# Will this change to a Trainium2 kernel pass its check?

The kernel runs 3 model parts in a row (fastc, vitl, phimoe) on the 8 cores of one Trainium2 chip. It is written with Tile and Bass and kept as a source tree under src/, which a build step joins into one file. The check builds it, runs it in the instruction-level simulator with the race detector on, and compares the outputs with a reference. The source before the change passes.

## The change

~~~diff
--- a/src/fastc/qkv.py
+++ b/src/fastc/qkv.py
@@ -37,7 +37,7 @@
             sent[g, i] = dve.did(nc.vector.tensor_tensor(out, by_head(f.straight[:, i, :]), by_head(f.turned[:, i, :]), ALU.add))
         for g in range(GROUPS):
             turner.flip(lambda k: s.xn[g][:, 128 * k : 128 * k + 128], 4)
-            keep_warm(m, 2 if g else 5, 4)
+            keep_warm(m, 2 if g else 5, 4 if g else 3)
             hT = turner.scaled(f.hT[:, g, :, :], 4, lambda k: f.cols("g_a", k), lambda k: f.cols("b_a", k), alone=g == 0)
             project(g, 0, hT)
             project(g, 1, hT)
--- a/src/vitl/enter.py
+++ b/src/vitl/enter.py
@@ -1,7 +1,7 @@
 from src.common.consts import add_row
 from src.common.engines import Banks, section
 from src.common.names import ACT, ALU
-from src.common.warm import keep_warm, stay_warm
+from src.common.warm import keep_warm
 def blocks(t, part):
     return t[:, 64:1024].rearrange("p (r g t) -> p r g t", g=2, t=80)[:, :, part, :]
 def order_tokens(m, v, part):
@@ -33,10 +33,9 @@
     nc, pe, act, dve = m.nc, m.pe, m.act, m.dve
     with section(m, "vl_enter_0") as done:
         act.did(nc.scalar.activation(out=v.rinv[:, 0:1], in_=m.const.half[:, 0:1], func=ACT.Exp))
-        keep_warm(m, 4)
+        keep_warm(m, 8)
         order_tokens(m, v, 0)
         queries_keys(m, v, 0)
-        stay_warm(m, 11, dve.now())
         done.pe = [v.c_all[0], v.folded, m.const.ident, m.const.pick, m.arena.pairs[0], m.arena.pairs[1]]
         done.act = [v.rinv, m.const.half, v.kT, v.bias, m.arena.pairs[1]]
         done.dve = [v.qT, v.bias, m.arena.pairs[0]]
@@ -44,7 +43,7 @@
     with section(m, "vl_enter_1") as done:
         ready = order_tokens(m, v, 1)
         queries_keys(m, v, 1)
-        banks = Banks(m, (6, 7))
+        banks = Banks(m, (6, 7, 0, 2))
         pe.wait(ready)
         for pair in range(4):
             b = banks.take()
@@ -53,13 +52,13 @@
                 add_row(m, ps, v.bv2[:, :], 0, 128)
                 for k in range(4):
                     last = nc.tensor.matmul(ps, lhsT=v.c[:, k, first : first + 128], rhs=v.folded[:, k, 256:384], start=False, stop=k == 3)
-            line = act if b == 6 else dve
+            line = act if pair == 3 else dve
             line.wait(pe.did(last))
             src = m.arena.bank(b)[:, 0:256].rearrange("p (a c) -> p a c", c=64)
             out = v.V[:, 2 * pair : 2 * pair + 2, :, :].rearrange("p t h c -> p (t h) c")[:, :, 0:64]
             banks.give(b, line.did(nc.scalar.copy(out=out, in_=src) if line is act else nc.vector.tensor_copy(out=out, in_=src)))
         done.pe = [v.c_all[1], v.c, v.folded, v.bv2, m.const.pick, *m.arena.pairs]
-        done.act = [v.kT, v.V, v.bias, *m.arena.pairs[1:]]
-        done.dve = [v.qT, v.V, v.bias, m.arena.pairs[0], m.arena.pairs[2], m.arena.pairs[3]]
+        done.act = [v.kT, v.V, v.bias, m.arena.pairs[1], m.arena.pairs[2]]
+        done.dve = [v.qT, v.V, v.bias, *m.arena.pairs]
         done.pool = [v.c_all[1], v.c]
 
~~~

## Review

The change widens the bank rotation in src/vitl/enter.py, drops a stay_warm and raises a keep_warm count there, and alters the third argument of a keep_warm in src/fastc/qkv.py. Which instructions in src/vitl/enter.py use banks 0 and 2 before the new Banks(m, (6, 7, 0, 2)) loop?

~~~text
$ cat -n src/vitl/enter.py | sed -n '1,70p'
1	from src.common.consts import add_row
2	from src.common.engines import Banks, section
3	from src.common.names import ACT, ALU
4	from src.common.warm import keep_warm, stay_warm
5	def blocks(t, part):
6	    return t[:, 64:1024].rearrange("p (r g t) -> p r g t", g=2, t=80)[:, :, part, :]
7	def order_tokens(m, v, part):
8	    pool, g = m.pool, m.nc.gpsimd
9	    if part:
10	        pool.did(g.tensor_copy(out=v.c[:, :, 0:64], in_=v.c_all[1][:, 1, :, 16:80]))
11	    for k in range(4):
12	        t = pool.did(g.tensor_copy(out=blocks(v.c[:, k, :], part), in_=v.c_all[part][:, 2:8, k, :]))
13	    return t
14	def queries_keys(m, v, part):
15	    nc, pe, act, dve = m.nc, m.pe, m.act, m.dve
16	    def emit(ps, first, cores, skip, to):
17	        for j, (line, out) in enumerate(((dve, v.qT), (act, v.kT))):
18	            rhs = v.c_all[part][:, first : first + cores, :, skip:80]
19	            for k in range(4):
20	                t = nc.tensor.matmul(ps[j], lhsT=v.folded[:, k, 128 * j : 128 * j + 128], rhs=rhs[:, :, k, :], start=k == 0, stop=k == 3)
21	            line.wait(pe.did(t))
22	            for h in range(2):
23	                p = slice(64 * h, 64 * h + 64)
24	                src, dst = ps[j][p, :].rearrange("p (r t) -> p r t", r=cores), to(out[0:64, h, :])
25	                if j:
26	                    act.did(nc.scalar.activation(out=dst, in_=src, func=ACT.Identity, bias=v.bias[p, j : j + 1]))
27	                else:
28	                    dve.did(nc.vector.tensor_scalar(dst, src, v.bias[p, j : j + 1], None, ALU.add))
29	    emit([m.arena.bank(part)[:, 0:480], m.arena.bank(2 + part)[:, 0:480]], 2, 6, 0, lambda t: blocks(t, part))
30	    if part:
31	        emit([m.arena.bank(4)[:, 0:64], m.arena.bank(5)[:, 0:64]], 1, 1, 16, lambda t: t[:, 0:64].rearrange("p (r t) -> p r t", r=1))
32	def enter(m, v):
33	    nc, pe, act, dve = m.nc, m.pe, m.act, m.dve
34	    with section(m, "vl_enter_0") as done:
35	        act.did(nc.scalar.activation(out=v.rinv[:, 0:1], in_=m.const.half[:, 0:1], func=ACT.Exp))
36	        keep_warm(m, 4)
37	        order_tokens(m, v, 0)
38	        queries_keys(m, v, 0)
39	        stay_warm(m, 11, dve.now())
40	        done.pe = [v.c_all[0], v.folded, m.const.ident, m.const.pick, m.arena.pairs[0], m.arena.pairs[1]]
41	        done.act = [v.rinv, m.const.half, v.kT, v.bias, m.arena.pairs[1]]
42	        done.dve = [v.qT, v.bias, m.arena.pairs[0]]
43	        done.pool = [v.c_all[0], v.c]
44	    with section(m, "vl_enter_1") as done:
45	        ready = order_tokens(m, v, 1)
46	        queries_keys(m, v, 1)
47	        banks = Banks(m, (6, 7))
48	        pe.wait(ready)
49	        for pair in range(4):
50	            b = banks.take()
51	            for t in range(2):
52	                ps, first = m.arena.bank(b)[:, 128 * t : 128 * t + 128], 128 * (2 * pair + t)
53	                add_row(m, ps, v.bv2[:, :], 0, 128)
54	                for k in range(4):
55	                    last = nc.tensor.matmul(ps, lhsT=v.c[:, k, first : first + 128], rhs=v.folded[:, k, 256:384], start=False, stop=k == 3)
56	            line = act if b == 6 else dve
57	            line.wait(pe.did(last))
58	            src = m.arena.bank(b)[:, 0:256].rearrange("p (a c) -> p a c", c=64)
59	            out = v.V[:, 2 * pair : 2 * pair + 2, :, :].rearrange("p t h c -> p (t h) c")[:, :, 0:64]
60	            banks.give(b, line.did(nc.scalar.copy(out=out, in_=src) if line is act else nc.vector.tensor_copy(out=out, in_=src)))
61	        done.pe = [v.c_all[1], v.c, v.folded, v.bv2, m.const.pick, *m.arena.pairs]
62	        done.act = [v.kT, v.V, v.bias, *m.arena.pairs[1:]]
63	        done.dve = [v.qT, v.V, v.bias, m.arena.pairs[0], m.arena.pairs[2], m.arena.pairs[3]]
64	        done.pool = [v.c_all[1], v.c]
~~~

Lines 29 to 47 show section vl_enter_0 using banks 0 and 2 (DVE reads bank 0, ACT reads bank 2), and the new rotation returns to them in vl_enter_1. Where are section, Banks, keep_warm, stay_warm and arena pairs defined and used in src/?

~~~text
$ grep -rnE 'def section|class Banks|def keep_warm|def stay_warm|keep_warm\(|stay_warm\(|Banks\(|pairs\b' src
src/vitl/mlp.py:33:        keep_warm(m, 11)
src/vitl/mlp.py:38:        keep_warm(m, 3)
src/vitl/mlp.py:39:        done.pe = [v.mix_got, m.const.ident, m.const.pick, v.b_o, v.mixT, v.wo, *s.xn, m.arena.pairs[0], m.arena.pairs[2], m.arena.pairs[3]]
src/vitl/mlp.py:40:        done.act = [v.mixT, v.hT, v.cols.cols, m.arena.pairs[3]]
src/vitl/mlp.py:41:        done.dve = [v.mixT, v.hT, v.cols.cols, v.x, v.xr, *s.own(), *s.xn, m.arena.pairs[2], m.arena.pairs[3]]
src/vitl/mlp.py:47:        banks, hid = Banks(m, (0, 1, 2, 3)), []
src/vitl/mlp.py:70:        done.pe = [v.up[3], *v.down, v.hT, v.hid, *s.xn, m.const.ident, *m.arena.pairs]
src/vitl/mlp.py:71:        done.act = [v.hid, v.rinv, m.const.half, v.cols.cols, h.cT, m.arena.pairs[0], m.arena.pairs[1], m.arena.pairs[3]]
src/vitl/mlp.py:72:        done.dve = [v.y1, v.xb, h.cT, *s.own(), *s.xn, m.arena.pairs[2], m.arena.pairs[3]]
src/vitl/fold.py:30:        done.act += [v.cols.cols, self.m.arena.pairs[2]]
src/vitl/fold.py:35:        done.pe = [v.raw, v.ba16, v.bv, m.const.pick, m.arena.pairs[1]]
src/vitl/fold.py:36:        done.dve = [v.bias, v.bv2, v.cols.cols, m.arena.pairs[1]]
src/vitl/enter.py:36:        keep_warm(m, 4)
src/vitl/enter.py:39:        stay_warm(m, 11, dve.now())
src/vitl/enter.py:40:        done.pe = [v.c_all[0], v.folded, m.const.ident, m.const.pick, m.arena.pairs[0], m.arena.pairs[1]]
src/vitl/enter.py:41:        done.act = [v.rinv, m.const.half, v.kT, v.bias, m.arena.pairs[1]]
src/vitl/enter.py:42:        done.dve = [v.qT, v.bias, m.arena.pairs[0]]
src/vitl/enter.py:47:        banks = Banks(m, (6, 7))
src/vitl/enter.py:61:        done.pe = [v.c_all[1], v.c, v.folded, v.bv2, m.const.pick, *m.arena.pairs]
src/vitl/enter.py:62:        done.act = [v.kT, v.V, v.bias, *m.arena.pairs[1:]]
src/vitl/enter.py:63:        done.dve = [v.qT, v.V, v.bias, m.arena.pairs[0], m.arena.pairs[2], m.arena.pairs[3]]
src/vitl/attend.py:29:        stay_warm(m, 8, a.pair_free[0])
src/vitl/attend.py:31:        done.pe = [v.qT, v.kT, v.V, m.const.tops, m.const.minus, m.const.ident, m.const.pick, *v.PT, *m.arena.pairs]
src/vitl/attend.py:32:        done.act = [v.qT, v.rinv, m.const.half, *v.PT, *m.arena.pairs[2:]]
src/vitl/attend.py:33:        done.dve = [m.const.tops, v.rinv, v.mix_send, m.arena.pairs[0], m.arena.pairs[1], m.arena.pairs[3]]
src/common/warm.py:4:def stay_warm(m, n, free=None):
src/common/warm.py:6:    keep_warm(m, n - 1)
src/common/warm.py:8:def keep_warm(m, n, bank=0):
src/common/arena.py:9:        self.pairs = [nc.alloc_psum_tensor(f"banks{2 * i}{2 * i + 1}", [128, 2, BANK], F32) for i in range(4)]
src/common/arena.py:23:        return self.pairs[i // 2][:, i % 2, :]
src/common/engines.py:26:def section(m, name):
src/common/engines.py:42:class Banks:
src/common/attention.py:9:        self.ring, self.norm = Banks(m, (4, 5, 6)), None
src/common/attention.py:19:        ps = self.m.arena.pairs[p][:, :, :].rearrange("p b c -> p (b c)")
src/common/norms.py:66:            self.done.at(self.free[i], m.arena.pairs[3], self.home)
src/common/norms.py:82:            self.done.at(ticks[-1], m.arena.pairs[3], self.home)
src/common/norms.py:83:        self.done.at(self.flipped[1], m.arena.pairs[3])
src/phimoe/leave.py:9:        keep_warm(m, 9, 1)
src/phimoe/leave.py:21:        done.pe = [h.mixT, h.wo, m.const.ident, m.const.pick, m.arena.pairs[0]]
src/phimoe/leave.py:22:        done.dve = [h.mix_all, h.mixT, h.y1_all, h.y2, m.arena.pairs[0]]
(80 lines in all)
~~~

Definitions lie in src/common/warm.py line 4 on, src/common/engines.py lines 26 and 42, and src/common/arena.py line 9. How do section, done lists, Banks take and give, wait and did count and wait?

~~~text
$ cat -n src/common/engines.py | sed -n '1,70p'
1	from contextlib import contextmanager
2	class Line:
3	    def __init__(self, sem, engine):
4	        self.engine, self.sem, self.n, self.seen = engine, sem, 0, {}
5	    def did(self, ins):
6	        ins.then_inc(self.sem, 1)
7	        self.n += 1
8	        return self, self.n
9	    def wait(self, *ticks):
10	        for tick in ticks:
11	            if tick is None:
12	                continue
13	            line, n = tick
14	            if self.seen.get(line, 0) < n:
15	                self.engine.wait_ge(line.sem, n)
16	                self.seen[line] = n
17	    def now(self):
18	        return self, self.n
19	class Done:
20	    def __init__(self):
21	        self.pe, self.act, self.dve, self.pool, self.more = [], [], [], [], {}
22	    def at(self, tick, *tensors):
23	        line, n = tick
24	        self.more.setdefault((line.sem, n), []).extend(tensors)
25	@contextmanager
26	def section(m, name):
27	    lines = {"pe": m.pe, "act": m.act, "dve": m.dve, "pool": m.pool}
28	    for line in lines.values():
29	        line.n, line.seen = 0, {}
30	    done, table = Done(), {}
31	    with m.tc.tile_critical(name=name, done=table):
32	        yield done
33	        for key, line in lines.items():
34	            tensors = getattr(done, key)
35	            assert line.n > 0 or not tensors, (name, key)
36	            if line.n:
37	                table.setdefault((line.sem, line.n), []).extend(whole(t) for t in tensors)
38	        for key, tensors in done.more.items():
39	            table.setdefault(key, []).extend(whole(t) for t in tensors)
40	def whole(t):
41	    return t[(slice(None),) * len(t.shape)]
42	class Banks:
43	    def __init__(self, m, banks):
44	        self.m, self.banks, self.turn, self.free = m, banks, 0, {}
45	    def take(self):
46	        b = self.banks[self.turn % len(self.banks)]
47	        self.turn += 1
48	        self.m.pe.wait(self.free.get(b))
49	        return b
50	    def give(self, b, tick):
51	        self.free[b] = tick
~~~

Banks.take has no wait on a bank's first turn, so banks 0 and 2 rely on the border between sections; counts restart at zero in src/common/engines.py lines 28 and 29. In src/common/warm.py keep_warm has a third argument named bank. Which bank and bytes does keep_warm write, and what does stay_warm wait for?

~~~text
$ cat -n src/common/warm.py | sed -n '1,30p'
1	def idle_matmul(m, out):
2	    pick = m.const.pick[:, :, :].rearrange("p j c -> p (j c)")
3	    return m.nc.tensor.matmul(out, lhsT=m.const.ident[:, :], rhs=pick[:, 0:512], start=True, stop=True)
4	def stay_warm(m, n, free=None):
5	    m.pe.wait(free)
6	    keep_warm(m, n - 1)
7	    m.pe.did(idle_matmul(m, m.arena.bank(0)))
8	def keep_warm(m, n, bank=0):
9	    for _ in range(n):
10	        idle_matmul(m, m.arena.bank(bank))
~~~

keep_warm overwrites 512 columns of its chosen bank with start=True, and stay_warm waits on the given tick and increments the PE line. In src/fastc/qkv.py, which banks hold live data when keep_warm moves to bank 3 for g equal to 0?

~~~text
$ cat -n src/fastc/qkv.py | sed -n '1,75p'
1	from src.common.consts import add_row
2	from src.common.engines import section
3	from src.common.exchange import swap
4	from src.common.names import ACT, ALU
5	from src.common.norms import Turner, in_turn
6	from src.common.warm import keep_warm
7	from src.fastc.config import GROUPS, HALO, OWN, OWN_ROWS, ROWS
8	from src.fastc.ffn import add_bias
9	HALF = OWN // 2
10	def queries_keys(m, f):
11	    nc, pe, act, dve, s = m.nc, m.pe, m.act, m.dve, f.norm
12	    first = f.late.n - 8
13	    with section(m, "queries_keys") as done:
14	        turner, raw_in, rot_in, sent = Turner(m, done, f.hT, ROWS), {}, {}, {}
15	        def project(g, i, hT):
16	            pe.wait(raw_in.get((g - 1, i)))
17	            for a in range(4):
18	                ps = m.arena.bank(i)[:, a * HALF : (a + 1) * HALF]
19	                for n, k in enumerate(in_turn(4, g == 0)):
20	                    pe.wait(hT[k])
21	                    nc.tensor.matmul(ps, lhsT=f.wqk[:, k, 4 * i + a, :, :].rearrange("p c e -> p (c e)"), rhs=f.hT[:, g, k, OWN_ROWS[g]], start=n == 0, stop=False)
22	                last = add_bias(m, ps, f.late.rows, first + 4 * i + a, HALF)
23	            act.wait(pe.did(last), rot_in.get((g - 1, i)))
24	            raw_in[g, i] = act.did(nc.scalar.copy(out=f.raw[:, i, :], in_=m.arena.bank(i)[:, 0 : 4 * HALF]))
25	        def rotate(g, i):
26	            ps, heads = m.arena.bank(2 + i)[:, 0 : 4 * HALF], [128, 4, HALF]
27	            pe.wait(raw_in[g, i], rot_in.get((g - 1, i)))
28	            turned = pe.did(nc.tensor.matmul(ps, lhsT=f.rot[:, :], rhs=f.raw[:, i, :], start=True, stop=True))
29	            cos, sin = (f.trigT[:, c, HALF * g : HALF * g + HALF].unsqueeze(1).to_broadcast(heads) for c in range(2))
30	            by_head = lambda t: t.rearrange("p (a t) -> p a t", a=4)
31	            dve.wait(raw_in[g, i])
32	            straight = dve.did(nc.vector.tensor_tensor(by_head(f.straight[:, i, :]), by_head(f.raw[:, i, :]), cos, ALU.mult))
33	            dve.wait(turned)
34	            rot_in[g, i] = dve.did(nc.vector.tensor_tensor(by_head(f.turned[:, i, :]), by_head(ps), sin, ALU.mult))
35	            dve.wait(straight, rot_in[g, i])
36	            out = f.qk[:, 4 * i : 4 * i + 4, HALF * g : HALF * g + HALF]
37	            sent[g, i] = dve.did(nc.vector.tensor_tensor(out, by_head(f.straight[:, i, :]), by_head(f.turned[:, i, :]), ALU.add))
38	        for g in range(GROUPS):
39	            turner.flip(lambda k: s.xn[g][:, 128 * k : 128 * k + 128], 4)
40	            keep_warm(m, 2 if g else 5, 4)
41	            hT = turner.scaled(f.hT[:, g, :, :], 4, lambda k: f.cols("g_a", k), lambda k: f.cols("b_a", k), alone=g == 0)
42	            project(g, 0, hT)
43	            project(g, 1, hT)
44	            rotate(g, 0)
45	            rotate(g, 1)
46	        done.pe = [*s.xn, f.late.rows, m.const.ident, m.const.pick, f.hT, f.wqk, f.rot, f.raw, *m.arena.pairs[0:3]]
47	        done.act = [f.raw, f.late.cols, m.arena.pairs[0]]
48	        done.dve = [f.late.cols, f.trigT, f.raw, f.straight, f.turned, f.qk, m.arena.pairs[1]]
49	def values(m, f):
50	    nc, pe, act = m.nc, m.pe, m.act
51	    with section(m, "values") as done:
52	        for g in range(GROUPS):
53	            ps = m.arena.bank(4 + g)[0:HALF, :]
54	            add_row(m, ps, *f.row("b_v"), HALF)
55	            for k in range(4):
56	                last = nc.tensor.matmul(ps, lhsT=f.hT[:, g, k, OWN_ROWS[g]], rhs=f.wv[:, k, :], start=False, stop=k == 3)
57	            act.wait(pe.did(last))
58	            act.did(nc.scalar.copy(out=f.v[g][:, :, :].rearrange("p s c -> p (s c)"), in_=ps))
59	        act.did(nc.scalar.activation(out=f.rinv[:, 1:2], in_=m.const.half[0:84, 0:1], func=ACT.Exp))
60	        done.pe = [m.const.pick, f.rows, f.hT, f.wv, m.arena.pairs[2]]
61	        done.act = [*f.v, f.rinv, m.const.half, m.arena.pairs[2]]
62	def to_heads(f):
63	    return (swap(f.qT[0:64, HALO : HALO + 1280].rearrange("p (r t) -> p r t", t=OWN), f.qk[0:64, :, :], "R p S t -> S p R t"),
64	            swap(f.kT[0:64, :].rearrange("p (r t) -> p r t", t=OWN), f.qk[64:128, :, :], "R p S t -> S p R t"))
65	def values_to_heads(f):
66	    return (swap(f.V[0:HALF, 0:8, 0:64], f.v[0][:, :, :], "R p S c -> S p R c"),
67	            swap(f.V[HALF:128, 0:8, 0:64], f.v[1][0:48, :, :], "R p S c -> S p R c"),
68	            swap(f.V[:, 8:10, 0:64], f.v[1][48:HALF, :, :], "R (j p) S c -> S (R p) j c", p=16))
~~~

In queries_keys bank 3 is written later by rotate at src/fastc/qkv.py lines 26 to 28 on PE, after keep_warm. Which pages in docs describe tile_critical with a done table and its entry waits?

~~~text
$ grep -rnE 'tile_critical|done=' docs
(library or docs, not printed)
~~~

The docs grep pointed to the critical-sections part of docs/trainium-docs/programming-models/02-tile.md, lines 118 to 160. What do those lines promise about entry waits and ordering?

~~~text
$ cat -n docs/trainium-docs/programming-models/02-tile.md | sed -n '116,170p'
(library or docs, not printed)
~~~

The page states that, with done, where an instruction of the body uses a tensor Tile has it wait for the work that came before on that tensor, that later code which depends on what the body does with a tile in the table waits for the value given for that tile, that listed values count from the section's entry, and that order among the body's own instructions is left to the kernel. Where does src/ call enter, queries_keys, values and the sections around them?

~~~text
$ grep -rnE 'enter\(|queries_keys\(|values\(|attend\(|fold|attention\(|leave\(|section\(m|section\(self' src
src/vitl/mlp.py:24:    with section(m, "vl_project") as done:
src/vitl/mlp.py:45:    with section(m, "vl_mlp") as done:
src/vitl/state.py:35:        self.raw, self.folded = (stream.place(n, 6, b, k, 384) for n, b, k in (("vl_raw", 0, 8), ("vl_folded", 6144, 4)))
src/vitl/state.py:49:        with section(m, "vl_load_late") as done:
src/vitl/fold.py:14:            t = dve.did(nc.vector.scalar_tensor_tensor(v.folded[:, k, :], v.raw[:, 4 + k, :], c("g_a", 4 + k), v.low[:, :], ALU.mult, ALU.add))
src/vitl/fold.py:31:        done.dve += [v.low, v.raw, v.folded, v.cols.cols, v.ba16, v.qT, v.kT, v.V, v.bv2, v.b_o]
src/vitl/fold.py:32:def fold_bias_now(m, v):
src/vitl/fold.py:33:    with section(m, "fold_bias") as done:
src/vitl/fold.py:34:        fold_bias(m, v)
src/vitl/fold.py:37:def fold_bias(m, v):
src/vitl/enter.py:14:def queries_keys(m, v, part):
src/vitl/enter.py:20:                t = nc.tensor.matmul(ps[j], lhsT=v.folded[:, k, 128 * j : 128 * j + 128], rhs=rhs[:, :, k, :], start=k == 0, stop=k == 3)
src/vitl/enter.py:32:def enter(m, v):
src/vitl/enter.py:34:    with section(m, "vl_enter_0") as done:
src/vitl/enter.py:38:        queries_keys(m, v, 0)
src/vitl/enter.py:40:        done.pe = [v.c_all[0], v.folded, m.const.ident, m.const.pick, m.arena.pairs[0], m.arena.pairs[1]]
src/vitl/enter.py:44:    with section(m, "vl_enter_1") as done:
src/vitl/enter.py:46:        queries_keys(m, v, 1)
src/vitl/enter.py:55:                    last = nc.tensor.matmul(ps, lhsT=v.c[:, k, first : first + 128], rhs=v.folded[:, k, 256:384], start=False, stop=k == 3)
src/vitl/enter.py:61:        done.pe = [v.c_all[1], v.c, v.folded, v.bv2, m.const.pick, *m.arena.pairs]
src/vitl/attend.py:25:def attend(m, v):
src/vitl/attend.py:26:    with section(m, "vl_attend") as done:
src/schedule.py:20:from src.vitl.fold import Fold, fold_bias_now
src/schedule.py:27:        queries_keys(m, f)
src/schedule.py:30:        values(m, f)
src/schedule.py:34:        fc_attend.attend(m, f)
src/schedule.py:45:        fold_bias_now(m, v)
src/schedule.py:49:    enter(m, v)
src/schedule.py:55:        vl_attend.attend(m, v)
src/schedule.py:68:        ph_attend.attend(m, h)
src/schedule.py:73:        leave(m, h)
src/common/engines.py:26:def section(m, name):
src/common/engines.py:28:    for line in lines.values():
src/common/stream.py:19:        with section(self.m, "load") as done:
src/common/stream.py:22:            next(iter(done.more.values())).extend(behind)
src/common/attention.py:15:        assert all(next(rest, None) is None for rest in self.left.values())
src/phimoe/leave.py:6:def leave(m, h):
src/phimoe/leave.py:8:    with section(m, "ph_leave") as done:
src/phimoe/prepare.py:22:    with section(m, "ph_prepare") as done:
src/phimoe/attend.py:54:def attend(m, h):
(60 lines in all)
~~~

What runs before and after enter and queries_keys in src/schedule.py?

~~~text
$ cat -n src/schedule.py | sed -n '1,80p'
1	from src.common.exchange import aside, in_written_order, opened
2	from src.common.names import BF16
3	from src.common.stream import Stream, hold
4	from src.fastc import attend as fc_attend
5	from src.fastc.conv import conv
6	from src.fastc.config import EPS
7	from src.fastc.ffn import ffn, then_norm
8	from src.fastc.final import second_group, then_out, to_next, to_rows, turn_out
9	from src.fastc.qkv import queries_keys, to_heads, values, values_to_heads
10	from src.fastc.start import Meanwhile, load_small, start
11	from src.fastc.state import Fastc
12	from src.phimoe import attend as ph_attend
13	from src.phimoe.leave import leave, mix_to_all, y2_to_all
14	from src.phimoe.prepare import prepare
15	from src.phimoe.qkv import last_rows
16	from src.phimoe.qkv import to_rows as y1_to_rows
17	from src.phimoe.state import Phimoe
18	from src.vitl import attend as vl_attend
19	from src.vitl.enter import enter
20	from src.vitl.fold import Fold, fold_bias_now
21	from src.vitl.mlp import mlp, project
22	from src.vitl.state import Vitl
23	def fastc(m, f, v, h, stream):
24	    start(m, f, stream)
25	    ffn(m, f, f.xin, "f1", f.f1up, f.f1down, Meanwhile(m, f), then_norm(m, f, EPS), 3)
26	    with opened(m, [f.qT[0:64, :], f.kT[0:64, :]], 2) as cc:
27	        queries_keys(m, f)
28	        cc.send(*to_heads(f))
29	    with opened(m, [f.V[:, :, 0:64]], 3, "values") as cc:
30	        values(m, f)
31	        cc.send(*values_to_heads(f))
32	    stream.start(4, 5, 6, behind=(f.kT, f.V))
33	    with opened(m, [f.mix_got[0:84, :, :]], 1) as cc:
34	        fc_attend.attend(m, f)
35	        cc.send(fc_attend.to_owners(f))
36	    load_small(m, f, v, h)
37	    stream.start(7, 8, 9, behind=(f.mix_got,))
38	    with opened(m, [c[:, :, :, :] for c in v.c_all], 2) as cc:
39	        conv(m, f)
40	        stream.start(10, 11)
41	        ffn(m, f, f.x, "f2", f.f2up, f.f2down, Fold(m, v), then_out(m, f), 5, now=(0,))
42	        turn_out(m, f, 0)
43	        cc.send(to_next(f, v, 0))
44	        second_group(m, f)
45	        fold_bias_now(m, v)
46	        turn_out(m, f, 1)
47	        cc.send(to_next(f, v, 1))
48	def vitl(m, f, v, h, stream, y0_all):
49	    enter(m, v)
50	    stream.start(12, 13, behind=v.c_all)
51	    aside(m, (), *to_rows(f, y0_all))
52	    stream.start(14)
53	    v.load_late(m, y0_all)
54	    with opened(m, [v.mix_got[:, :, :]], 1) as cc:
55	        vl_attend.attend(m, v)
56	        cc.send(vl_attend.to_owners(v))
57	    m.nc.sync.dma_start(out=m.outs[0][:, :], in_=y0_all[:, :])
58	    project(m, v)
59	    with opened(m, [h.c_all[:, :, :]], 1) as cc:
60	        stream.start(15, behind=(v.mix_got,))
61	        mlp(m, v, h)
62	        cc.send(last_rows(h))
63	    stream.start(16, 17)
64	def phimoe(m, v, h):
65	    aside(m, (), y1_to_rows(v, h))
66	    prepare(m, h)
67	    with opened(m, [h.mix_all[:, :, :]], 1) as cc:
68	        ph_attend.attend(m, h)
69	        cc.send(mix_to_all(h))
70	    hold(m, (h.mix_all,))
71	    m.nc.sync.dma_start(out=m.outs[1][:, :].rearrange("(r p) f -> p r f", p=128), in_=h.y1_all[:, :, :])
72	    with opened(m, [h.y2_all[h.norm.p, :]], 1) as cc:
73	        leave(m, h)
74	        cc.send(y2_to_all(h))
75	    m.nc.sync.dma_start(out=m.outs[2][:, :], in_=h.y2_all[h.norm.p, :])
76	def run(m):
77	    y0_all = m.nc.dram_tensor("y0_all", [1280, 512], BF16)
78	    stream = Stream(m)
79	    f, v, h = Fastc(m, stream), Vitl(m, stream), Phimoe(m, stream)
80	    m.arena.check()
~~~

The reading of src/schedule.py sets the order of sections, with ffn preceding queries_keys. Which readers of bank 3 does ffn have, and where does it release pairs[1]?

~~~text
$ cat -n src/fastc/ffn.py | sed -n '1,75p'
1	from src.common.consts import add_row
2	from src.common.engines import Banks, section
3	from src.common.names import ACT, ALU
4	from src.common.norms import Turner, in_turn
5	from src.common.warm import keep_warm
6	from src.fastc.config import GROUPS, HIDDEN, ROWS
7	def add_bias(m, out, rows, r, n):
8	    return m.nc.tensor.matmul(out, lhsT=rows[:, :], rhs=m.const.ident[:, r : r + 1].to_broadcast([128, n]), start=False, stop=True)
9	def up_tiles(m, f, up, tag, hT, banks):
10	    nc, pe, act, ticks = m.nc, m.pe, m.act, []
11	    for t in range(16):
12	        b, w, c = banks.take(), up[t * len(up) // 16], t * 128 % (HIDDEN // len(up))
13	        ps = m.arena.bank(b)[:, 0 : GROUPS * ROWS].rearrange("p (g t) -> p g t", g=GROUPS)
14	        for i, k in enumerate(in_turn(4)):
15	            pe.wait(hT[0][k], hT[1][k])
16	            last = nc.tensor.matmul(ps, lhsT=w[:, k, c : c + 128], rhs=f.hT[:, :, k, :], start=i == 0, stop=i == 3)
17	        act.wait(pe.did(last))
18	        ticks.append(act.did(nc.scalar.activation(out=f.hid[:, :, t, :], in_=ps, func=ACT.Silu, bias=f.cols(f"b_{tag}up", t))))
19	        banks.give(b, ticks[t])
20	    return ticks
21	def ffn(m, f, x, tag, up, down, meanwhile, tail, warm, now=(0, 1)):
22	    nc, pe, act, s = m.nc, m.pe, m.act, f.norm
23	    rows, columns = 16 // len(down), f.early if tag == "f1" else f.late
24	    row, at = f.row("b_" + tag + "down")
25	    with section(m, "ffn_" + tag) as done:
26	        meanwhile.before()
27	        turner, hT = Turner(m, done, f.hT, ROWS), []
28	        for g in range(GROUPS):
29	            turner.flip(lambda k: s.xn[g][:, 128 * k : 128 * k + 128], 4)
30	            done.at(pe.now(), s.xn[g])
31	            keep_warm(m, 3 if g else warm, 3)
32	            hT.append(turner.scaled(f.hT[:, g, :, :], 4, lambda k: f.cols("g_" + tag, k), lambda k: f.cols("b_" + tag, k), alone=g == 0))
33	        meanwhile.emit()
34	        hid = up_tiles(m, f, up, tag, hT, Banks(m, (0, 1, 2, 3)))
35	        meanwhile.later(hid[1])
36	        done.at(pe.now(), f.hT, m.arena.pairs[0], m.arena.pairs[1])
37	        done.at(act.now(), m.arena.pairs[0], m.arena.pairs[1])
38	        for g in range(GROUPS):
39	            ps = m.arena.bank(4 + g)[0:ROWS, :]
40	            add_row(m, ps, row, at, ROWS)
41	            for k in range(16):
42	                pe.wait(hid[k])
43	                last = nc.tensor.matmul(ps, lhsT=f.hid[:, g, k, :], rhs=down[k // rows][:, k % rows, :], start=False, stop=k == 15)
44	            made = pe.did(last)
45	            if g in now:
46	                join(m, f, done, x, g, made, tail)
47	            if g == 0:
48	                meanwhile.between()
49	        meanwhile.end()
50	        done.pe += [*up, *down, f.rows, m.const.ident, m.const.pick, f.hid, m.arena.pairs[2]]
51	        done.act += [columns.cols, f.hid]
52	        done.dve += [f.x, *s.own(), columns.cols]
53	        done.pool += [s.rstd, s.mv, m.const.half]
54	        meanwhile.last(done)
55	def join(m, f, done, x, g, made, tail):
56	    m.dve.wait(made)
57	    t = m.dve.did(m.nc.vector.scalar_tensor_tensor(f.x[:, g, :], m.arena.bank(4 + g)[0:ROWS, :], 0.5, x[:, g, :], ALU.mult, ALU.add))
58	    done.at(t, m.arena.pairs[2], x.tensor if hasattr(x, "tensor") else x)
59	    tail(done, g, t)
60	def then_norm(m, f, eps):
61	    def tail(done, g, tick):
62	        done.at(f.norm.norm(m, g, f.x[:, g, :], eps, tick), f.norm.xn[g])
63	    return tail
~~~

ffn lists pairs[0] and pairs[1] at src/fastc/ffn.py lines 36 and 37, and the last reader of banks 2 and 3 before line 37 is ACT in up_tiles. src/fastc/start.py defines Meanwhile, which runs inside that ffn section. Does any part of Meanwhile touch bank 2 or 3, or add done entries that cover them?

~~~text
$ cat -n src/fastc/start.py | sed -n '52,116p'
52	        for t in (*(x[:, :] for x in f.norm.xn), f.mix_got[:, :, :]):
53	            m.pool.did(nc.gpsimd.memset(t, 0.0))
54	        done.pool = [*m.const.all(), f.norm.mv, f.mix_got]
55	        for x in f.norm.xn:
56	            done.at(m.pool.now(), x)
57	    with section(m, "first_norm") as done:
58	        keep_warm(m, 11)
59	        pe.did(nc.tensor.matmul(m.arena.bank(0)[:, 0:128], lhsT=m.const.ident[:, :], rhs=m.const.ident[:, :], start=True, stop=True))
60	        act.did(nc.scalar.activation(out=f.rinv[:, 0:1], in_=m.const.half[0:ROWS, 0:1], func=ACT.Silu))
61	        for g, t in enumerate(f.norm.norm_both(m, [lambda g=g: (f.xin[:, g, :], None) for g in range(GROUPS)], EPS)):
62	            done.at(t, f.norm.xn[g])
63	        done.pe = [m.const.ident, m.const.pick, m.arena.pairs[0]]
64	        done.act = [m.const.half, f.rinv]
65	        done.dve = [f.xin, *f.norm.own()]
66	        done.pool = [m.const.half, f.norm.mv, f.norm.rstd]
67	class Meanwhile:
68	    def __init__(self, m, f):
69	        self.m, self.f = m, f
70	    def before(self):
71	        m, f = self.m, self.f
72	        ticks = [c.turn(m, bank, scaled) for c, bank, scaled in ((f.early, 5, ()), (f.taps, 4, (("taps", 0, 36, 0.5),)))]
73	        m.act.wait(ticks[0])
74	        m.dve.wait(ticks[1])
75	    def emit(self):
76	        m, f, nc, dve = self.m, self.f, self.m.nc, self.m.dve
77	        for k in range(4):
78	            for j in range(TAPS):
79	                dve.did(nc.vector.tensor_scalar(f.diag[:, k, j, :], m.const.ident[:, :], f.taps("taps", 4 * j + k), None, ALU.mult))
80	        zero = [dve.did(nc.vector.memset(t, 0.0)) for t in (f.rot[:, :], f.qT[:, :], f.kT[:, :])][-1]
81	        dve.wait(zero)
82	        dve.did(nc.vector.memset(f.kT[64:65, :], 1.0))
83	        dve.did(nc.vector.memset(f.V[:, :, 64:65], 1.0))
84	        for a in (0, 64):
85	            dve.did(nc.vector.tensor_copy(out=f.rot[a : a + 32, a + 32 : a + 64], in_=m.const.ident[a : a + 32, a : a + 32]))
86	            dve.did(nc.vector.tensor_copy(out=f.rot[a + 32 : a + 64, a : a + 32], in_=m.const.minus[a + 32 : a + 64, a + 32 : a + 64]))
87	        self.made = dve.now()
88	    def later(self, tick):
89	        m, f, nc, act = self.m, self.f, self.m.nc, self.m.act
90	        for j in range(2):
91	            for g in range(2):
92	                self.trig = act.did(nc.scalar.copy(out=f.trig[:, j, g, :, :], in_=f.angles[:, j, g, :].unsqueeze(1).to_broadcast([80, 4, 32])))
93	    def between(self):
94	        m, f = self.m, self.f
95	        for c, w in enumerate((f.wq, f.wk)):
96	            self.wqk = m.dve.did(m.nc.vector.tensor_copy(out=f.wqk[:, :, :, c, :], in_=w[:, :, :].rearrange("p k (h c) -> p k h c", c=64)))
97	    def end(self):
98	        m, f, nc, pe, act = self.m, self.f, self.m.nc, self.m.pe, self.m.act
99	        act.wait(f.late.turn(m, 0, line=act))
100	        c = f.late.at["b_pw1"] + 4
101	        act.did(nc.scalar.mul(f.late.cols[:, c : c + 4], f.late.cols[:, c : c + 4], 0.5))
102	        pe.wait(self.trig)
103	        for j in range(2):
104	            ps = m.arena.bank16(1)[:, j * OWN : (j + 1) * OWN]
105	            for g in range(2):
106	                last = nc.tensor.transpose(ps[:, g * 80 : g * 80 + 80], f.trig[:, j, g, :, :].rearrange("p c n -> p (c n)"), m.const.ident[0:80, 0:80])
107	        act.wait(pe.did(last))
108	        act.did(nc.scalar.copy(out=f.trigT[:, :, :].rearrange("p j t -> p (j t)"), in_=m.arena.bank16(1)[:, 0 : 2 * OWN]))
109	    def last(self, done):
110	        f, m = self.f, self.m
111	        done.pe += [f.early.rows, f.taps.rows, f.late.rows, f.trig]
112	        done.at(self.wqk, f.wqk, f.wq, f.wk)
113	        done.act += [f.trig, f.angles, f.late.cols, f.trigT, m.arena.pairs[0]]
114	        done.at(self.made, f.diag, f.taps.cols, m.const.ident, m.const.minus, f.rot, f.qT, f.kT, f.V)
~~~

Meanwhile uses bank 1 at src/fastc/start.py line 104, and lines 72 and 99 set the banks of turn to 5, 4 and 0. The name dropped from the import of src/vitl/enter.py is unused.

## Verdict

1. The change gives vl_enter_1 four banks (6, 7, 0, 2), puts three of four V copies on DVE (pairs 0 to 2) and the last on ACT, drops stay_warm from vl_enter_0 and moves one keep_warm from bank 4 to bank 3.
2. Reuse inside vl_enter_1: before, banks.give guarded the second turns. Now four pairs take four banks once. queries_keys with part 1 uses banks 1, 3, 4 and 5 (enter.py lines 29 and 31), so banks 0 and 2 are free of it.
3. Across the border, DVE reads bank 0 and ACT bank 2 in vl_enter_0. done.dve lists pairs[0] and done.act pairs[1] at their last counts; Tile makes the later PE writes wait for them.
4. Without stay_warm, the last counted PE matmul is the kT one, behind every keep_warm matmul, so the PE entries stay true.
5. Release: ACT reads banks 3, 5 and 2 (pairs 1, 2); DVE reads 1, 4, 6, 7 and 0 (pairs 0, 2, 3). The new lists cover these; the extra pairs[1] for DVE is harmless. Both list v.V for vl_attend.
6. Bank 3 in queries_keys: rotate overwrites it later on PE with start=True (qkv.py lines 26 to 28). Its earlier reader, ACT in up_tiles, is listed at ffn.py line 37; PE lists pairs[0:3].
7. The weightiest risk is step 3, and the listed ticks close it. No new wait forms a cycle.

Forecast: passes.

## The check

~~~text
tile_stack_fastc_vitl_phimoe.py: 36 modules, 1640 lines
Relative error of output 0 in the simulator: 3.694e-03
Relative error of output 1 in the simulator: 4.542e-03
Relative error of output 2 in the simulator: 5.460e-03
1 passed
~~~

## What the pass rests on

The run passed with all three outputs near 0.4 to 0.5 percent error, so the border between vl_enter_0 and vl_enter_1 held. Do the docs say whether the race detector compares recorded order through semaphores or actual times of the accesses?

~~~text
$ grep -rnE 'race.detect|RaceCondition|happens.before|vector.clock' docs
(library or docs, not printed)
~~~

The docs grep is to show how the detector orders accesses. Which lines of the passed src/vitl/enter.py now hold the done lists of vl_enter_0 and the four-bank loop, so that a patch can copy them whole?

~~~text
$ cat -n src/vitl/enter.py | sed -n '32,64p'
32	def enter(m, v):
33	    nc, pe, act, dve = m.nc, m.pe, m.act, m.dve
34	    with section(m, "vl_enter_0") as done:
35	        act.did(nc.scalar.activation(out=v.rinv[:, 0:1], in_=m.const.half[:, 0:1], func=ACT.Exp))
36	        keep_warm(m, 8)
37	        order_tokens(m, v, 0)
38	        queries_keys(m, v, 0)
39	        done.pe = [v.c_all[0], v.folded, m.const.ident, m.const.pick, m.arena.pairs[0], m.arena.pairs[1]]
40	        done.act = [v.rinv, m.const.half, v.kT, v.bias, m.arena.pairs[1]]
41	        done.dve = [v.qT, v.bias, m.arena.pairs[0]]
42	        done.pool = [v.c_all[0], v.c]
43	    with section(m, "vl_enter_1") as done:
44	        ready = order_tokens(m, v, 1)
45	        queries_keys(m, v, 1)
46	        banks = Banks(m, (6, 7, 0, 2))
47	        pe.wait(ready)
48	        for pair in range(4):
49	            b = banks.take()
50	            for t in range(2):
51	                ps, first = m.arena.bank(b)[:, 128 * t : 128 * t + 128], 128 * (2 * pair + t)
52	                add_row(m, ps, v.bv2[:, :], 0, 128)
53	                for k in range(4):
54	                    last = nc.tensor.matmul(ps, lhsT=v.c[:, k, first : first + 128], rhs=v.folded[:, k, 256:384], start=False, stop=k == 3)
55	            line = act if pair == 3 else dve
56	            line.wait(pe.did(last))
57	            src = m.arena.bank(b)[:, 0:256].rearrange("p (a c) -> p a c", c=64)
58	            out = v.V[:, 2 * pair : 2 * pair + 2, :, :].rearrange("p t h c -> p (t h) c")[:, :, 0:64]
59	            banks.give(b, line.did(nc.scalar.copy(out=out, in_=src) if line is act else nc.vector.tensor_copy(out=out, in_=src)))
60	        done.pe = [v.c_all[1], v.c, v.folded, v.bv2, m.const.pick, *m.arena.pairs]
61	        done.act = [v.kT, v.V, v.bias, m.arena.pairs[1], m.arena.pairs[2]]
62	        done.dve = [v.qT, v.V, v.bias, *m.arena.pairs]
63	        done.pool = [v.c_all[1], v.c]
~~~

The docs/trainium-docs/memories/02-psum.md match says that the simulator's race detector raises PsumBankConflict when two engines access the same 32-partition quadrant of one bank with no order between them; lines 39 to 42 hold the done lists. If ACT no longer lists pairs[1], does any other order still hold the PE write of bank 2 in vl_enter_1 behind the ACT reads?

The entry m.arena.pairs[1] in done.act of vl_enter_0 (src/vitl/enter.py line 40) tells Tile that bank 2 is free only when ACT has read the kT products. Banks.take adds no wait on a first turn. Without the entry, pairs[1] counts as finished at the PE value, so the fourth V pair overwrites bank 2 with nothing ordering it behind the two ACT reads: a data race is likely.

~~~diff
--- a/src/vitl/enter.py
+++ b/src/vitl/enter.py
@@ -37,7 +37,7 @@
         order_tokens(m, v, 0)
         queries_keys(m, v, 0)
         done.pe = [v.c_all[0], v.folded, m.const.ident, m.const.pick, m.arena.pairs[0], m.arena.pairs[1]]
-        done.act = [v.rinv, m.const.half, v.kT, v.bias, m.arena.pairs[1]]
+        done.act = [v.rinv, m.const.half, v.kT, v.bias]
         done.dve = [v.qT, v.bias, m.arena.pairs[0]]
         done.pool = [v.c_all[0], v.c]
     with section(m, "vl_enter_1") as done:
~~~

PsumBankConflict: the race detector reports an unordered pair on PSUM tensor banks23, the ACT activation reading bank 2 at line 26 of src/vitl/enter.py against the PE matmul of add_row for the fourth V pair.

~~~text
tile_stack_fastc_vitl_phimoe.py: 36 modules, 1640 lines
E   concourse.bass_interp.WorkerRaceCondition: Worker process crashed during simulation: 1 (exit code 1), 2 (exit code 1), 3 (exit code 1), 4 (exit code 1), 5 (exit code 1), 6 (exit code 1), 7 (exit code 1), 8 (exit code 1)
E   Worker 1 raised bass_rust.PsumBankConflict: PSUM bank conflict (core 0): PE WRITE(banks23) and the earlier Activation READ(banks23) both use PSUM bank 2, partitions 0-31, and nothing orders them: the earlier instruction is Activation instruction #143 and engine PE is only synchronized with Activation instructions through #141. Two engines may not access one 2048-byte PSUM bank within the same 32-partition quadrant at the same time, reads included and whether or not their bytes overlap (here partitions 0-63 on Activation and 0-127 on PE): the bank is one single-ported RAM per partition and the hardware does not arbitrate. On trn2 the NEFF runs to completion and NRT reports TRAINIUM_NC_ERROR_TYPE_PSUM_COLLISION (NRT_EXEC_COMPLETED_WITH_ERR, code 1004), a colliding read can return corrupted data and a colliding Activation or DVE write is mostly dropped; measured for every pairing of a PE write, an Activation read or write and a DVE read or write in one block, clean across quadrants and across banks. Order the two with a semaphore wait, or put them on different banks. (neuron-cc's sc
E   Prior Instruction I-2234 : ACT Activation wait:S[did_pe]>=171 out=[dt.bfloat16@timed_kernel/vl_kT_177_set+64:[[2048, 64], [160, 6], [1, 80]]] in=[dt.float32@banks23_set:[[1024, 64], [1, 480]], dt.float32@timed_kernel/vl_bias_169_set+1:[[2, 64], [1, 1]], 1, 0] func=ActivationFunctionType.Identity  update:S[did_act]++1 layer=timed_kernel
E   Current Instruction I-2312 :  PE Matmult out=[dt.float32@banks23_set:[[1024, 128], [1, 128]]] in=[dt.bfloat16@timed_kernel/vl_bv2_171_set:[[128, 128], [1, 128]], dt.bfloat16@timed_kernel/pick_96_set:[[672, 128], [1, 128]]] start_tensor_calc=True stop_tensor_calc=False tile_size=(128, 128) tile_position=(0, 0)  layer=timed_kernel
E   Prior READ AP: PhysicalAccessPattern(ap=[[1024, 64], [1, 480]], offset=0, dtype=dt.float32, dynamic_ap_info=None, memref='banks23', memsetref='banks23_set', shape_register=None, bass_ap=None)
E   Current WRITE AP: PhysicalAccessPattern(ap=[[1024, 128], [1, 128]], offset=0, dtype=dt.float32, dynamic_ap_info=None, memref='banks23', memsetref='banks23_set', shape_register=None, bass_ap=None)
E   Prior Instruction Traceback:
E     File "test_sim_stack_fastc_vitl_phimoe.py", line 1161, in test_tile_stack_fastc_vitl_phimoe
E       _rtest()
E     File "test_sim_stack_fastc_vitl_phimoe.py", line 867, in test_tile_stack_fastc_vitl_phimoe
E       _ret = tile_stack_fastc_vitl_phimoe_kernel(tc, ins, outs)
E     File "src/main.py:12, in tile_stack_fastc_vitl_phimoe_kernel
E       schedule__run(common_machine__Machine(tc, ins, outs))
E     File "src/schedule.py:83, in schedule__run
E       schedule__vitl(m, f, v, h, stream, y0_all)
E     File "src/schedule.py:49, in schedule__vitl
E       vitl_enter__enter(m, v)
E     File "src/vitl/enter.py:38, in vitl_enter__enter
E       vitl_enter__queries_keys(m, v, 0)
E     File "src/vitl/enter.py:29, in vitl_enter__queries_keys
E       emit([m.arena.bank(part)[:, 0:480], m.arena.bank(2 + part)[:, 0:480]], 2, 6, 0, lambda t: vitl_enter__blocks(t, part))
E     File "src/vitl/enter.py:26, in emit
E       act.did(nc.scalar.activation(out=dst, in_=src, func=common_names__ACT.Identity, bias=v.bias[p, j : j + 1]))
E   Current Instruction Traceback:
E     File "test_sim_stack_fastc_vitl_phimoe.py", line 1161, in test_tile_stack_fastc_vitl_phimoe
E       _rtest()
E     File "test_sim_stack_fastc_vitl_phimoe.py", line 867, in test_tile_stack_fastc_vitl_phimoe
E       _ret = tile_stack_fastc_vitl_phimoe_kernel(tc, ins, outs)
E     File "src/main.py:12, in tile_stack_fastc_vitl_phimoe_kernel
E       schedule__run(common_machine__Machine(tc, ins, outs))
E     File "src/schedule.py:83, in schedule__run
E       schedule__vitl(m, f, v, h, stream, y0_all)
E     File "src/schedule.py:49, in schedule__vitl
E       vitl_enter__enter(m, v)
E     File "src/vitl/enter.py:52, in vitl_enter__enter
E       common_consts__add_row(m, ps, v.bv2[:, :], 0, 128)
E     File "src/common/consts.py:26, in common_consts__add_row
E       return m.nc.tensor.matmul(out, lhsT=m.const.pick[:, j, 0:n], rhs=rows, start=first, stop=last)
E   (The other workers' errors are in this exception's `raised`, and on stderr.)
1 failed
~~~

## Why

In `src/vitl/enter.py`, ACT reads bank 2 (tensor `banks23`, `m.arena.pairs[1]`) in `vl_enter_0`, and in the four-bank version PE overwrites it for the fourth V pair in `vl_enter_1`. `Banks.take` adds no wait on a bank's first turn, so the order rests on `done.act` of `vl_enter_0` listing `pairs[1]`. With that entry alone removed, the run raised `PsumBankConflict`: PE was synchronized with ACT instructions through #141, while the reported read was #143. The runs do not isolate the DVE entry for bank 0, the changed lists of `vl_enter_1`, the dropped `stay_warm` or the `keep_warm` on bank 3 in `src/fastc/qkv.py`.

In these runs, the kernel passed while the section whose ACT reads bank 2 listed `pairs[1]` in `done.act`, and with that entry removed from the four-bank version nothing ordered the next section's PE write behind the read.

Read before the verdict: src/vitl/enter.py:1-70, src/common/engines.py:1-70, src/common/warm.py:1-30, src/fastc/qkv.py:1-75, docs/trainium-docs/programming-models/02-tile.md:116-170, src/schedule.py:1-80, src/fastc/ffn.py:1-75, src/fastc/start.py:52-116.
